# Will this change to a Trainium2 kernel pass its check?

The kernel runs 3 model parts in a row (loftr, citri, dsdec) on the 8 cores of one Trainium2 chip. It is written with Tile and Bass and kept as a source tree under src/, which a build step joins into one file. The check builds it, runs it in the instruction-level simulator with the race detector on, and compares the outputs with a reference. The source before the change passes.

## The change

~~~diff
--- a/src/citri/conv.py
+++ b/src/citri/conv.py
@@ -1,13 +1,7 @@
 from src.citri.config import CONV_N, FIRST, OWN_IN, OWN_OUT, TAPS
 from src.common.ops import OP, spread
 BANKS = (0, 1, 7)
-def diagonals(k, n, b):
-    k.nc.vector.wait_ge(k.act, n.act)
-    k.nc.vector.wait_ge(k.pool, 2)
-    for j in range(TAPS):
-        k.nc.vector.tensor_scalar(k.a.diag[:, b, j, :], k.a.ident[:], k.a.vc2[:, j * 8 + b:j * 8 + b + 1], None, OP.mult).then_inc(k.dve, 1)
-    return n._replace(dve=n.dve + TAPS)
-def diagonals_on_pool(k, n, blocks, act):
+def diagonals(k, n, blocks, act):
     k.nc.gpsimd.wait_ge(k.act, act)
     for b in blocks:
         taps = k.a.vc2[:, 0:88].rearrange("p (j b) -> p j b", b=8)[:, :, b]
@@ -16,17 +10,15 @@
     return n._replace(pool=n.pool + len(blocks))
 def edges(k, n):
     nc, a = k.nc, k.a
-    nc.gpsimd.wait_ge(k.act, n.act)
-    nc.gpsimd.wait_ge(k.dve, n.dve)
+    for engine, sem, first, m, e in ((nc.vector, k.dve, 128, 5, 2), (nc.gpsimd, k.pool, 122, 6, 3)):
+        engine.wait_ge(k.act, n.act)
+        engine.wait_ge(k.dve, n.dve)
+        engine.tensor_scalar(a.y0c[:, :, first:first + m], a.y0c[:, :, first:first + m], a.edge[:, e:e + 1], None, OP.mult).then_inc(sem, 1)
     at = 0
     for first, m in (*OWN_IN, (150, 32)):
         nc.gpsimd.tensor_copy(a.y0o[:, :, at:at + m], a.y0c[:, :, first:first + m]).then_inc(k.pool, 1)
         at += m
-    nc.vector.wait_ge(k.act, n.act)
-    nc.vector.wait_ge(k.dve, n.dve)
-    for first, m, e in ((128, 5, 2), (122, 6, 3)):
-        nc.vector.tensor_scalar(a.y0c[:, :, first:first + m], a.y0c[:, :, first:first + m], a.edge[:, e:e + 1], None, OP.mult).then_inc(k.dve, 1)
-    return n._replace(dve=n.dve + 2, pool=n.pool + 3)
+    return n._replace(dve=n.dve + 1, pool=n.pool + 4)
 def run(k, n):
     nc, a = k.nc, k.a
     for b in range(8):
--- a/src/citri/load.py
+++ b/src/citri/load.py
@@ -1,5 +1,5 @@
 from src.common import consts, stream
-WUP, WDOWN, WSQ, WEX = 6, (10, 11, 14, 15), 12, 13
+WUP, WDOWN, WSQ, WEX = 4, (8, 9, 12, 13), 10, 11
 PIECES = ((0, 6), (6, 8), (8, 12), (12, 16))
 def second(k, start, counts):
     a, ins = k.a, k.ins
@@ -13,7 +13,8 @@
     consts.rows(k.nc.gpsimd, k.small[2], k.a.vr2b, [k.ins["citri_" + v] for v in ("g_a0", "b_a0", "b_up0", "b_down0", "b_sq0", "b_ex0", "ls0")])
 def taps(k, n):
     k.nc.tensor.wait_ge(k.small[1], 16)
-    return consts.turn(k, n, k.a.vr2, 88, 6, k.a.vc2[:, 0:88])
+    k.nc.tensor.wait_ge(k.act, n.act)
+    return consts.turn(k, n, k.a.vr2, 88, 0, k.a.vc2[:, 0:88])
 def columns(k, n):
     k.nc.tensor.wait_ge(k.small[2], 112)
     n = consts.turn(k, n, k.a.vr2b, 57, 2, k.a.vc2[:, 88:145])
--- a/src/citri/norm.py
+++ b/src/citri/norm.py
@@ -1,6 +1,6 @@
 from src.citri import conv
 from src.citri.config import VEC
-from src.common import norms
+from src.common import consts, norms
 def run(k, n, pe):
     nc, a = k.nc, k.a
     for i, (engine, copy, sem) in enumerate(((nc.scalar, nc.scalar.copy, k.act), (nc.vector, nc.vector.tensor_copy, k.dve), (nc.scalar, nc.scalar.copy, k.act))):
@@ -8,13 +8,16 @@
         for src, b, c, m in conv.parts(a, i):
             copy(a.ub[:, b, c], src).then_inc(sem, 1)
     n = n._replace(act=n.act + 4, dve=n.dve + 2)
+    consts.warm(k, 2, 8)
     nc.tensor.wait_ge(k.act, n.act)
     nc.tensor.wait_ge(k.dve, n.dve)
     n = norms.mean(k, n, a.ones10[:], 2, 128, [a.ub[:, b, :] for b in range(8)], a.mu2[:])
+    consts.warm(k, 6, 24)
     spans = (slice(0, 3), slice(3, 6), slice(6, 8))
     n = norms.center(k, n, [(src, a.c2[:, b, c], a.mu2[:, c], m) for i in range(3) for src, b, c, m in conv.parts(a, i)],
                      [(a.c2[:, s, :], a.c2q[:, s, :], 2 * i + 2) for i, s in enumerate(spans)])
     n = norms.deviation(k, n, a.ones10[:], 3, 128, [(a.c2q[:, b, :], n.act - 2 + b // 3) for b in range(8)], a.eps[:, 1:2], a.rs3[:])
+    consts.warm(k, 6, 18)
     g, s = VEC["g_a"], VEC["b_a"]
     return norms.scale(k, n, a.c2, a.rs3[:], a.h3, ((0, 1, 2, 3), (4, 5, 6, 7)), a.vc2[:, g:g + 8], a.vc2[:, s:s + 8])
 
--- a/src/common/arena.py
+++ b/src/common/arena.py
@@ -12,8 +12,8 @@
     return out, base
 CONST = [
     ("ident", [128, 128], BF), ("ones5", [128, 128], BF), ("ones10", [128, 128], BF), ("ones11", [128, 128], BF),
-    ("onesrow", [1, 512], BF), ("edge", [128, 4], F32), ("eps", [128, 2], F32), ("brow", [1, 4, 512], BF),
-    ("vr1", [36, 128], BF), ("vc1", [128, 36], F32), ("vr2", [88, 128], BF), ("vr2b", [57, 128], BF), ("vc2", [128, 145], F32),
+    ("e0", [128, 182], BF), ("edge", [128, 4], F32), ("eps", [128, 2], F32), ("brow", [128, 4, 512], BF),
+    ("vr1", [8, 128], BF), ("vr1b", [20, 128], BF), ("vc1", [128, 28], F32), ("vr2", [88, 128], BF), ("vr2b", [57, 128], BF), ("vc2", [128, 145], F32),
     ("vr3", [32, 128], BF), ("vc3", [128, 32], F32), ("turn", [64, 64], BF), ("gc", [6, 512], BF), ("cs", [64, 2], F32), ("csb", [64, 2], BF),
 ]
 ACT1 = [
--- a/src/common/consts.py
+++ b/src/common/consts.py
@@ -4,16 +4,23 @@
 from src.loftr.config import ROWS
 def fixed(k, n):
     nc, a = k.nc, k.a
-    for t, v in ((a.ones5[:], 1 / 512), (a.onesrow[:], 1.0), (a.eps[:, 0:1], 1e-5), (a.eps[:, 1:2], 1e-6), (a.ones10[:], 1 / 1024), (a.ones11[:], 1 / 2048)):
+    for t, v in ((a.ones5[:], 1 / 512), (a.brow[:], 0.0), (a.e0[:], 0.0)):
+        nc.vector.memset(t, v).then_inc(k.dve, 1)
+    nc.vector.wait_ge(k.dve, n.dve + 3)
+    for t, v in ((a.e0[0:1, :], 1.0), (a.eps[:, 0:1], 1e-5), (a.eps[:, 1:2], 1e-6)):
         nc.vector.memset(t, v).then_inc(k.dve, 1)
     nc.gpsimd.memset(a.ident[:], 0.0).then_inc(k.pool, 1)
     nc.gpsimd.wait_ge(k.pool, n.pool + 1)
     nc.gpsimd.affine_select(out=a.ident[:], in_=a.ident[:], compare_op=OP.not_equal, fill=1.0, base=0, pattern=[[-1, 128]], channel_multiplier=1).then_inc(k.pool, 1)
     return n._replace(dve=n.dve + 6, pool=n.pool + 2)
-def warm(k, count):
+def means(k, n):
+    for t, v in ((k.a.ones10[:], 1 / 1024), (k.a.ones11[:], 1 / 2048)):
+        k.nc.vector.memset(t, v).then_inc(k.dve, 1)
+    return n._replace(dve=n.dve + 2)
+def warm(k, bank, count):
     for i in range(count):
-        k.nc.tensor.matmul(k.a.f32(3)[:, 0:128], k.a.ones5[:], k.a.ones5[:], start=True, stop=True)
-def edges(k, pid):
+        k.nc.tensor.matmul(k.a.f32(bank)[:, 0:128], k.a.ones5[:], k.a.ones5[:], start=True, stop=True)
+def edges(k, engine, pid):
     table = np.ones((8, 128, 4), np.float32)
     own = np.zeros(256, np.float32)
     for first, count, before, after in ROWS:
@@ -22,7 +29,7 @@
     table[0, :, 2] = 0
     table[7, :, 3] = 0
     masks = k.nc.inline_tensor(table, name="masks")
-    k.nc.scalar.dma_start(out=k.a.edge[:], in_=masks[bass.ds(pid, 1), :, :].rearrange("o p f -> (o p) f")).then_inc(k.small[4], 16)
+    engine.dma_start(out=k.a.edge[:], in_=masks[bass.ds(pid, 1), :, :].rearrange("o p f -> (o p) f")).then_inc(k.small[4], 16)
 def rows(engine, sem, tile, vectors):
     at = 0
     for v in vectors:
--- a/src/common/kernel.py
+++ b/src/common/kernel.py
@@ -9,7 +9,7 @@
         self.a = Arena(tc.nc)
         self.pe, self.act, self.dve, self.pool = (tc.alloc_semaphore(f"at_{n}") for n in Counts._fields)
         self.ring = [tc.alloc_semaphore(f"ring{i}") for i in range(RING)]
-        self.small = [tc.alloc_semaphore(f"small{i}") for i in range(8)]
+        self.small = [tc.alloc_semaphore(f"small{i}") for i in range(11)]
         self.fin = [tc.alloc_semaphore(f"fin{i}") for i in range(9)]
         self.mark = [tc.alloc_semaphore(f"mark{i}") for i in range(8)]
 def close(k, n, fin):
--- a/src/dsdec/load.py
+++ b/src/dsdec/load.py
@@ -1,6 +1,6 @@
 from src.common import consts
 from src.common.ops import OP
-WQ, WKV, WUK, LAT, ROT, WGATE, WUV, WO, WUP, WDOWN = 16, 17, 18, 19, 22, 23, 24, 28, 29, 30
+WQ, WKV, WUK, LAT, ROT, WGATE, WUV, WO, WUP, WDOWN = 14, 15, 16, 17, 20, 21, 22, 26, 27, 28
 def vectors(k):
     a, ins, pool = k.a, k.ins, k.nc.gpsimd
     consts.rows(pool, k.small[3], a.vr3, [ins["dsdec_g_a"], ins["dsdec_g_m"]])
--- a/src/loftr/kv.py
+++ b/src/loftr/kv.py
@@ -1,41 +1,36 @@
-from src.common import stream
 from src.common.ops import AF, OP
 from src.loftr.config import TILES
-from src.loftr.load import WK, WV
-def project(k, n):
+KEYS, VALUES = (2, 3), (6, 7)
+def project(k, n, t, h):
     nc, a = k.nc, k.a
-    nc.tensor.wait_ge(k.dve, 2)
-    for i, (w, load, row, bank) in enumerate(((a.wk, WK, 0, 2), (a.wv, WV, 1, 4))):
-        for t, (first, m) in enumerate(TILES):
-            out = a.f32(bank + t)[:m, :]
-            nc.tensor.matmul(out, a.onesrow[0:1, 0:m], a.brow[0:1, row, :], start=True, stop=False)
-            if i == t == 0:
-                nc.tensor.wait_ge(k.act, n.act)
-                nc.tensor.wait_ge(k.dve, n.dve)
-            if t == 0:
-                stream.wait(nc.tensor, k, load)
-            for b in range(4):
-                ins = nc.tensor.matmul(out, a.hT[:, b, first:first + m], w[:, b, :], start=False, stop=b == 3)
-            ins.then_inc(k.pe, 1)
-    return n._replace(pe=n.pe + 4)
-def activate(k, n):
+    first, m = TILES[t]
+    for i, (w, sem, bank) in enumerate(((a.wk, k.small[8], KEYS[t]), (a.wv, k.small[9], VALUES[t]))):
+        out = a.f32(bank)[:m, :]
+        nc.tensor.wait_ge(sem, 32)
+        nc.tensor.matmul(out, a.e0[:, 0:m], a.brow[:, i, :], start=True, stop=False)
+        for b in range(4):
+            if i == 0:
+                nc.tensor.wait_ge(*((k.act, h.act - (5, 1)[t] + b) if b < 2 else (k.dve, h.dve - (4, 1)[t] + b - 2)))
+            ins = nc.tensor.matmul(out, a.hT[:, b, first:first + m], w[:, b, :], start=False, stop=b == 3)
+        ins.then_inc(k.pe, 1)
+    return n._replace(pe=n.pe + 2)
+def activate(k, n, pe):
     nc, a = k.nc, k.a
     nc.vector.wait_ge(k.small[4], 16)
     nc.scalar.wait_ge(k.small[4], 16)
     for t, (first, m) in enumerate(TILES):
         nc.vector.tensor_copy(a.vv[:m, t, :, 64:65], a.edge[:m, t:t + 1].unsqueeze(1).broadcast_to([m, 4, 1])).then_inc(k.dve, 1)
     for t, (first, m) in enumerate(TILES):
-        nc.vector.wait_ge(k.pe, n.pe - 3 + t)
-        nc.vector.tensor_scalar(a.neg[:m, t, :], a.f32(2 + t)[:m, :], 0.0, None, OP.min).then_inc(k.dve, 1)
-    for t, (first, m) in enumerate(TILES):
-        p = a.f32(2 + t)[:m, :]
-        nc.scalar.wait_ge(k.dve, n.dve + 3 + t)
+        p = a.f32(KEYS[t])[:m, :]
+        nc.vector.wait_ge(k.pe, pe[t] - 1)
+        nc.vector.tensor_scalar(a.neg[:m, t, :], p, 0.0, None, OP.min).then_inc(k.dve, 1)
+        nc.scalar.wait_ge(k.dve, n.dve + 2 * t + 3)
         nc.scalar.activation(out=a.ek[:m, t, :], in_=a.neg[:m, t, :], func=AF.Exp).then_inc(k.act, 1)
         nc.vector.wait_ge(k.act, n.act + 3 * t + 1)
         nc.vector.scalar_tensor_tensor(a.kk[:m, t, :], p, 0.0, a.ek[:m, t, :], OP.max, OP.add).then_inc(k.dve, 1)
-        v = a.f32(4 + t)[:m, :].rearrange("p (g c) -> p g c", g=4)
+        v = a.f32(VALUES[t])[:m, :].rearrange("p (g c) -> p g c", g=4)
         mask = a.edge[:m, t:t + 1]
-        nc.scalar.wait_ge(k.pe, n.pe - 1 + t)
+        nc.scalar.wait_ge(k.pe, pe[t])
         nc.scalar.activation(out=a.vv[:m, t, :, 0:64], in_=v[:, :, 0:64], func=AF.Copy, scale=mask).then_inc(k.act, 1)
         nc.scalar.activation(out=a.vv[:m, t, :, 65:129], in_=v[:, :, 64:128], func=AF.Copy, scale=mask).then_inc(k.act, 1)
     return n._replace(act=n.act + 6, dve=n.dve + 6)
--- a/src/loftr/load.py
+++ b/src/loftr/load.py
@@ -1,29 +1,31 @@
 import concourse.bass as bass
 from src.common import consts, stream
-WK, WV, WQ, WO, WMUP, WMDOWN = range(6)
-def weights(k, names):
+WQ, WO, WMUP, WMDOWN = range(4)
+def weights(k, *names):
     tiles = dict(w_k=k.a.wk, w_v=k.a.wv, w_q=k.a.wq, w_o=k.a.wo, w_mup=k.a.wmup, w_mdown=k.a.wmdown)
     return [(tiles[name][:], k.ins["loftr_" + name].rearrange("(b p) c -> p b c", p=128), ()) for name in names]
 def start(k):
-    a, ins = k.a, k.ins
-    x, pid = ins["loftr_x"], k.nc.scalar.partition_id()
+    a, ins, sp, act = k.a, k.ins, k.nc.sync, k.nc.scalar
+    x, pid = ins["loftr_x"], sp.partition_id()
+    def bias(engine, sem, i, name):
+        engine.dma_start(out=a.brow[0:1, i, :], in_=ins["loftr_" + name].rearrange("(o c) -> o c", o=1)).then_inc(sem, 16)
     for at, tile, first, n in ((pid * 116 + 90, 0, 0, 128), ((pid * 12 + 91) % 96, 1, 0, 5), (pid * 12, 1, 5, 17), (pid * 32 + 1024, 1, 22, 32)):
-        k.nc.scalar.dma_start(out=a.x[first:first + n, tile, :], in_=x[bass.ds(at, n), :]).then_inc(k.small[5 + tile], 16)
-    consts.edges(k, pid)
-    sp, sem = k.nc.sync, k.small[0]
-    def bias(i, name):
-        sp.dma_start(out=a.brow[0:1, i, :], in_=ins["loftr_" + name].rearrange("(o c) -> o c", o=1)).then_inc(sem, 16)
-    stream.run(k, WK, weights(k, ["w_k"]))
-    consts.rows(sp, sem, a.vr1, [ins["loftr_g_a"], ins["loftr_b_a"]])
-    bias(0, "b_k")
-    bias(1, "b_v")
-    stream.run(k, WV, weights(k, ["w_v"]))
-    bias(2, "b_q")
-    consts.rows(sp, sem, a.vr1[8:], [ins["loftr_" + v] for v in ("g_m", "b_m", "b_mup", "b_mdown")])
-    bias(3, "b_o")
-    stream.run(k, WQ, weights(k, ["w_q", "w_o", "w_mup", "w_mdown"]))
+        sp.dma_start(out=a.x[first:first + n, tile, :], in_=x[bass.ds(at, n), :]).then_inc(k.small[5 + tile], 16)
+    consts.edges(k, sp, pid)
+    consts.rows(act, k.small[0], a.vr1, [ins["loftr_g_a"], ins["loftr_b_a"]])
+    act.wait_ge(k.dve, 2)
+    for i, (sem, w, b) in enumerate(((k.small[8], "w_k", "b_k"), (k.small[9], "w_v", "b_v"))):
+        ((out, src, _),) = weights(k, w)
+        act.dma_start(out=out, in_=src).then_inc(sem, 16)
+        bias(act, sem, i, b)
+    act.preload_act_table_set("natural_log_exp_and_others")
+    sp.wait_ge(k.dve, 2)
+    bias(sp, k.small[7], 2, "b_q")
+    bias(sp, k.small[7], 3, "b_o")
+    stream.run(k, WQ, weights(k, "w_q"))
+    consts.rows(sp, k.small[7], a.vr1b, [ins["loftr_" + v] for v in ("g_m", "b_m", "b_mup", "b_mdown")])
+    stream.run(k, WO, weights(k, "w_o", "w_mup", "w_mdown"))
 def columns(k, n):
-    k.nc.tensor.wait_ge(k.small[0], 160)
-    k.nc.tensor.wait_ge(k.pool, 2)
-    return consts.turn(k, n, k.a.vr1, 28, 7, k.a.vc1[:, 0:28])
+    k.nc.tensor.wait_ge(k.small[7], 96)
+    return consts.turn(k, n, k.a.vr1b, 20, 4, k.a.vc1[:, 8:28])
 
--- a/src/loftr/mlp.py
+++ b/src/loftr/mlp.py
@@ -1,4 +1,4 @@
-from src.common import norms, stream
+from src.common import consts, norms, stream
 from src.common.ops import AF, OP
 from src.loftr.config import NP, VEC
 from src.loftr.load import WMDOWN, WMUP
@@ -10,12 +10,15 @@
     nc.scalar.wait_ge(k.pe, n.pe)
     nc.scalar.copy(a.x1b[:, 2:4, :], half[1]).then_inc(k.act, 1)
     n = n._replace(act=n.act + 1, dve=n.dve + 1)
+    consts.warm(k, 1, 6)
     nc.tensor.wait_ge(k.act, n.act)
     nc.tensor.wait_ge(k.dve, n.dve)
     n = norms.mean(k, n, a.ones5[:], 7, NP, [a.x1b[:, b, :] for b in range(4)], a.mu1[:])
+    consts.warm(k, 1, 16)
     n = norms.center(k, n, [(half[h], a.c1[:, 2 * h:2 * h + 2, :], a.mu1[:], 2) for h in range(2)],
                      [(a.c1[:, 2 * h:2 * h + 2, :], a.c1q[:, 2 * h:2 * h + 2, :], h + 1) for h in range(2)])
     n = norms.deviation(k, n, a.ones5[:], 0, NP, [(a.c1q[:, b, :], n.act - 1 + b // 2) for b in range(4)], a.eps[:, 0:1], a.rs2[:])
+    consts.warm(k, 1, 16)
     return norms.scale(k, n, a.c1, a.rs2[:], a.h2, ((0, 1), (2, 3)), a.vc1[:, VEC["g_m"]:VEC["g_m"] + 4], a.vc1[:, VEC["b_m"]:VEC["b_m"] + 4])
 def up(k, n):
     nc, a = k.nc, k.a
@@ -35,6 +38,7 @@
 def down(k, n):
     nc, a = k.nc, k.a
     stream.wait(nc.tensor, k, WMDOWN)
+    nc.scalar.preload_act_table_set("natural_log_exp_and_others")
     for o in range(4):
         at = (o % 2) * NP
         out = a.f32(5 + o // 2)[:, at:at + NP]
--- a/src/loftr/norm.py
+++ b/src/loftr/norm.py
@@ -1,33 +1,51 @@
+from src.common import consts
 from src.common.ops import AF, OP
-from src.loftr.config import NP, TILES, VEC
+from src.loftr.config import TILES, VEC
 def run(k, n):
     nc, a = k.nc, k.a
-    for t, (first, m) in enumerate(TILES):
+    g, s = VEC["g_a"], VEC["b_a"]
+    def stats(t, m):
+        at = n.dve + 3 * t
         nc.vector.wait_ge(k.small[5 + t], (16, 48)[t])
         nc.vector.bn_stats(out=a.st1[:m, t, :], in_=a.x[:m, t, :]).then_inc(k.dve, 1)
-        nc.vector.wait_ge(k.dve, n.dve + 2 * t + 1)
+        nc.vector.wait_ge(k.dve, at + 1)
         nc.vector.bn_aggr(out=a.mv1[:m, t, :], in_=a.st1[:m, t, :]).then_inc(k.dve, 1)
-    for t, (first, m) in enumerate(TILES):
-        nc.scalar.wait_ge(k.dve, n.dve + 2 * t + 2)
+        nc.scalar.wait_ge(k.dve, at + 2)
         nc.scalar.activation(out=a.rs1[:m, t:t + 1], in_=a.mv1[:m, t, 1:2], func=AF.Ln, bias=a.eps[:m, 0:1]).then_inc(k.act, 1)
-        nc.scalar.wait_ge(k.act, n.act + 2 * t + 1)
+        nc.scalar.wait_ge(k.act, n.act + 5 * t + 1)
         nc.scalar.activation(out=a.rs1[:m, t:t + 1], in_=a.rs1[:m, t:t + 1], func=AF.Exp, scale=-0.5).then_inc(k.act, 1)
-        nc.vector.wait_ge(k.act, n.act + 2 * t + 2)
+    def rows(t, m):
+        nc.vector.wait_ge(k.act, n.act + 5 * t + 2)
         nc.vector.tensor_scalar(a.xh[:m, t, :], a.x[:m, t, :], a.mv1[:m, t, 0:1], a.rs1[:m, t:t + 1], OP.subtract, OP.mult).then_inc(k.dve, 1)
-        nc.tensor.wait_ge(k.dve, n.dve + 5 + t)
+        nc.tensor.wait_ge(k.dve, n.dve + 5 * t + 3)
         for b in range(4):
-            at = (b % 2) * NP + first
-            ins = nc.tensor.transpose(a.bf(b // 2)[:, at:at + m], a.xh[:m, t, b * 128:b * 128 + 128], a.ident[:m, :m])
+            ins = nc.tensor.transpose(a.bf(4 * t + b // 2)[:, b % 2 * 128:b % 2 * 128 + m], a.xh[:m, t, b * 128:b * 128 + 128], a.ident[:m, :m])
         ins.then_inc(k.pe, 1)
-    g, s = VEC["g_a"], VEC["b_a"]
+    def blocks(t, first, m, half):
+        for b in (2 * half, 2 * half + 1):
+            src = a.bf(4 * t + half)[:, b % 2 * 128:b % 2 * 128 + m]
+            out, gain, bias = a.hT[:, b, first:first + m], a.vc1[:, g + b:g + b + 1], a.vc1[:, s + b:s + b + 1]
+            if half == 0:
+                nc.scalar.activation(out=out, in_=src, func=AF.Identity, scale=gain, bias=bias).then_inc(k.act, 1)
+            else:
+                nc.vector.tensor_scalar(out, src, gain, bias, OP.mult, OP.add).then_inc(k.dve, 1)
+    (f0, m0), (f1, m1) = TILES
+    stats(0, m0)
+    nc.tensor.wait_ge(k.small[0], 32)
+    nc.tensor.wait_ge(k.pool, 2)
+    consts.turn(k, n, a.vr1, 8, 7, a.vc1[:, 0:8])
+    rows(0, m0)
     nc.scalar.wait_ge(k.pe, n.pe + 2)
+    nc.scalar.wait_ge(k.act, n.act + 3)
+    blocks(0, f0, m0, 0)
+    stats(1, m1)
     nc.vector.wait_ge(k.pe, n.pe + 2)
-    nc.vector.wait_ge(k.act, n.act)
-    for b in range(4):
-        src = a.bf(b // 2)[:, (b % 2) * NP:(b % 2) * NP + NP]
-        if b < 2:
-            nc.scalar.activation(out=a.hT[:, b, :], in_=src, func=AF.Identity, scale=a.vc1[:, g + b:g + b + 1], bias=a.vc1[:, s + b:s + b + 1]).then_inc(k.act, 1)
-        else:
-            nc.vector.tensor_scalar(a.hT[:, b, :], src, a.vc1[:, g + b:g + b + 1], a.vc1[:, s + b:s + b + 1], OP.mult, OP.add).then_inc(k.dve, 1)
-    return n._replace(pe=n.pe + 2, act=n.act + 6, dve=n.dve + 8)
+    nc.vector.wait_ge(k.act, n.act + 3)
+    blocks(0, f0, m0, 1)
+    rows(1, m1)
+    nc.scalar.wait_ge(k.pe, n.pe + 3)
+    blocks(1, f1, m1, 0)
+    nc.vector.wait_ge(k.pe, n.pe + 3)
+    blocks(1, f1, m1, 1)
+    return n._replace(pe=n.pe + 3, act=n.act + 9, dve=n.dve + 10)
 
--- a/src/loftr/oproj.py
+++ b/src/loftr/oproj.py
@@ -10,7 +10,7 @@
         c = slice(b * 128, b * 128 + 128)
         for t, (first, m) in enumerate(TILES):
             add(b, a.x[:m, t, c], a.ident[:m, :m], start=b % 2 == 0 and t == 0, cols=slice(first, first + m))
-        add(b, a.brow[0:1, 3, c], a.onesrow[0:1, 0:NP])
+        add(b, a.brow[:, 3, c], a.e0[:])
     stream.wait(nc.tensor, k, WO)
     for h in range(2):
         nc.tensor.wait_ge(k.dve, n.dve - 1 + h)
--- a/src/loftr/query.py
+++ b/src/loftr/query.py
@@ -5,22 +5,23 @@
 def project(k, n):
     nc, a = k.nc, k.a
     stream.wait(nc.tensor, k, WQ)
+    nc.tensor.wait_ge(k.small[7], 96)
     for h in range(2):
         for b in (2 * h, 2 * h + 1):
-            out = a.f32(6 + h)[:, (b % 2) * NP:(b % 2) * NP + NP]
-            nc.tensor.matmul(out, a.brow[0:1, 2, b * 128:b * 128 + 128], a.onesrow[0:1, 0:NP], start=True, stop=False)
+            out = a.f32(4 + h)[:, (b % 2) * NP:(b % 2) * NP + NP]
+            nc.tensor.matmul(out, a.brow[:, 2, b * 128:b * 128 + 128], a.e0[:], start=True, stop=False)
             for i in range(4):
                 ins = nc.tensor.matmul(out, a.wq[:, i, b * 128:b * 128 + 128], a.hT[:, i, :], start=False, stop=i == 3)
         ins.then_inc(k.pe, 1)
     for h in range(2):
         nc.vector.wait_ge(k.pe, n.pe + h + 1)
-        nc.vector.tensor_scalar(a.neg[:, h, 0:2 * NP], a.f32(6 + h)[:, 0:2 * NP], 0.0, None, OP.min).then_inc(k.dve, 1)
+        nc.vector.tensor_scalar(a.neg[:, h, 0:2 * NP], a.f32(4 + h)[:, 0:2 * NP], 0.0, None, OP.min).then_inc(k.dve, 1)
     for h in range(2):
         ek = a.ek[:, h, 0:2 * NP]
         nc.scalar.wait_ge(k.dve, n.dve + h + 1)
         nc.scalar.activation(out=ek, in_=a.neg[:, h, 0:2 * NP], func=AF.Exp).then_inc(k.act, 1)
         nc.vector.wait_ge(k.act, n.act + h + 1)
-        nc.vector.scalar_tensor_tensor(a.qT[:, 2 * h:2 * h + 2, :].rearrange("p b c -> p (b c)"), a.f32(6 + h)[:, 0:2 * NP], 0.0, ek, OP.max, OP.add).then_inc(k.dve, 1)
+        nc.vector.scalar_tensor_tensor(a.qT[:, 2 * h:2 * h + 2, :].rearrange("p b c -> p (b c)"), a.f32(4 + h)[:, 0:2 * NP], 0.0, ek, OP.max, OP.add).then_inc(k.dve, 1)
     return n._replace(pe=n.pe + 2, act=n.act + 2, dve=n.dve + 4)
 def mix(k, n):
     nc, a = k.nc, k.a
--- a/src/schedule.py
+++ b/src/schedule.py
@@ -15,36 +15,34 @@
     done |= {(k.mark[m], value): k.a.pick(name, "") for m, value, name in ready}
     return k.tc.tile_critical(name=f"section{i}", done=done)
 def first(k):
-    with section(k, 0, "01234567", "ident ones5 ones10 ones11 onesrow eps edge x vr1 brow vc1 xh st1 mv1 rs1 hT neg ek kk vv qT sn sd wk wv wq wo wmup wmdown "
+    with section(k, 0, "01234567", "ident ones5 ones10 ones11 e0 eps edge x vr1 vr1b brow vc1 xh st1 mv1 rs1 hT neg ek kk vv qT sn sd wk wv wq wo wmup wmdown "
                  "vr2 vr2b vc2 gl diag vr3 gc csb", (0, 4, "ssend")):
         load.start(k)
-        k.nc.scalar.preload_act_table_set("natural_log_exp_and_others")
         n = consts.fixed(k, START)
         k.nc.tensor.wait_ge(k.dve, 1)
-        consts.warm(k, 36)
+        consts.warm(k, 3, 60)
         load2.vectors(k)
         load3.vectors(k)
-        n = load.columns(k, n)
+        n = h = norm.run(k, n)
+        n = t0 = kv.project(k, n, 0, h)
         n = taps = load2.taps(k, n)
-        n = norm.run(k, n)
-        n = kv.project(k, n)
-        n = conv.diagonals(k, n, 1)
-        n = kv.activate(k, n)
+        n = t1 = kv.project(k, n, 1, h)
+        n = kv.activate(k, n, (t0.pe, t1.pe))
         n = kv.state(k, n, k.mark[0])
         n = query.project(k, n)
         n = load2.columns(k, n)
-        n = conv.diagonals(k, n, 2)
+        n = load.columns(k, n)
+        n = consts.means(k, n)
         n = state.blank(k, n)
-        n = conv.diagonals_on_pool(k, n, (0,), taps.act)
-        k.nc.tensor.wait_ge(k.dve, n.dve - 11)
-        consts.warm(k, 24)
+        n = conv.diagonals(k, n, (0, 1), taps.act)
+        consts.warm(k, 3, 24)
         close(k, n, k.fin[0])
     return n
 def second(k, n):
-    with section(k, 1, "01234567", "ident onesrow eps edge sall sn sd qT neg mixT x brow wo x1b mu1 c1 c1q rs2 h2 vc1 vc2 diag wmup hid1 wmdown wup wdown wsq wex y0c y0o ones5 "
+    with section(k, 1, "01234567", "ident e0 ones5 eps edge sall sn sd qT neg mixT x brow wo x1b mu1 c1 c1q rs2 h2 vc1 vc2 diag wmup hid1 wmdown wup wdown wsq wex y0c y0o "
                  "vr3 vc3 csb cs turn"):
         n = load3.columns(k, n)
-        n = conv.diagonals_on_pool(k, n, (3, 4, 5, 6), 0)
+        n = conv.diagonals(k, n, range(2, 8), 0)
         n = t = state.total(k, n)
         n = query.mix(k, n)
         q = n
@@ -52,14 +50,13 @@
         n = mlp.norm(k, n)
         n = u = mlp.up(k, n)
         n = load3.turn(k, n)
-        n = conv.diagonals(k, n, 7)
         n = mlp.down(k, n)
         stream.run(k, load2.WUP, load2.second(k, t.pe, (q.pe, o.pe, u.pe, n.pe)))
         n = conv.edges(k, n)
         close(k, n, k.fin[1])
     return n
 def third(k, n):
-    with section(k, 2, "01234567", "ident eps diag y0c y0o y0r ub mu2 ones10 c2 c2q rs3 h3 vc2 wup hid2 wdown yT ysum ysb wsq wq3 wkv wuk wukT lat latT qs qpad",
+    with section(k, 2, "01234567", "ident eps diag y0c y0o y0r ub mu2 ones10 c2 c2q rs3 h3 vc2 wup hid2 wdown yT ysum ysb wsq wq3 wkv wuk wukT lat latT qs qpad ones5",
                  (1, 3, "e2s")):
         n = c = conv.run(k, n)
         n = t = out.turn(k, n)
~~~

## Review

The change moves PSUM banks, semaphores, stream load numbers and biases in section 0 and beyond. In which order does section 0 of src/schedule.py run the stages, and which tiles and banks does it hold?

~~~text
$ cat -n src/schedule.py | sed -n '1,80p'
1	from src.citri import conv, ffn, gate
2	from src.citri import load as load2
3	from src.citri import norm as norm2
4	from src.citri import out as out2
5	from src.common import consts, exchange, softmax, stream
6	from src.common.kernel import CLOSERS, START, close
7	from src.dsdec import attend, cache, final, latent
8	from src.dsdec import ffn as ffn3
9	from src.dsdec import load as load3
10	from src.dsdec import query as query3
11	from src.dsdec.config import SCALE
12	from src.loftr import kv, load, mlp, norm, oproj, out, query, state
13	def section(k, i, banks, names, *ready):
14	    done = {(k.fin[i], CLOSERS): k.a.pick(names, banks)}
15	    done |= {(k.mark[m], value): k.a.pick(name, "") for m, value, name in ready}
16	    return k.tc.tile_critical(name=f"section{i}", done=done)
17	def first(k):
18	    with section(k, 0, "01234567", "ident ones5 ones10 ones11 onesrow eps edge x vr1 brow vc1 xh st1 mv1 rs1 hT neg ek kk vv qT sn sd wk wv wq wo wmup wmdown "
19	                 "vr2 vr2b vc2 gl diag vr3 gc csb", (0, 4, "ssend")):
20	        load.start(k)
21	        k.nc.scalar.preload_act_table_set("natural_log_exp_and_others")
22	        n = consts.fixed(k, START)
23	        k.nc.tensor.wait_ge(k.dve, 1)
24	        consts.warm(k, 36)
25	        load2.vectors(k)
26	        load3.vectors(k)
27	        n = load.columns(k, n)
28	        n = taps = load2.taps(k, n)
29	        n = norm.run(k, n)
30	        n = kv.project(k, n)
31	        n = conv.diagonals(k, n, 1)
32	        n = kv.activate(k, n)
33	        n = kv.state(k, n, k.mark[0])
34	        n = query.project(k, n)
35	        n = load2.columns(k, n)
36	        n = conv.diagonals(k, n, 2)
37	        n = state.blank(k, n)
38	        n = conv.diagonals_on_pool(k, n, (0,), taps.act)
39	        k.nc.tensor.wait_ge(k.dve, n.dve - 11)
40	        consts.warm(k, 24)
41	        close(k, n, k.fin[0])
42	    return n
43	def second(k, n):
44	    with section(k, 1, "01234567", "ident onesrow eps edge sall sn sd qT neg mixT x brow wo x1b mu1 c1 c1q rs2 h2 vc1 vc2 diag wmup hid1 wmdown wup wdown wsq wex y0c y0o ones5 "
45	                 "vr3 vc3 csb cs turn"):
46	        n = load3.columns(k, n)
47	        n = conv.diagonals_on_pool(k, n, (3, 4, 5, 6), 0)
48	        n = t = state.total(k, n)
49	        n = query.mix(k, n)
50	        q = n
51	        n = o = oproj.run(k, n)
52	        n = mlp.norm(k, n)
53	        n = u = mlp.up(k, n)
54	        n = load3.turn(k, n)
55	        n = conv.diagonals(k, n, 7)
56	        n = mlp.down(k, n)
57	        stream.run(k, load2.WUP, load2.second(k, t.pe, (q.pe, o.pe, u.pe, n.pe)))
58	        n = conv.edges(k, n)
59	        close(k, n, k.fin[1])
60	    return n
61	def third(k, n):
62	    with section(k, 2, "01234567", "ident eps diag y0c y0o y0r ub mu2 ones10 c2 c2q rs3 h3 vc2 wup hid2 wdown yT ysum ysb wsq wq3 wkv wuk wukT lat latT qs qpad",
63	                 (1, 3, "e2s")):
64	        n = c = conv.run(k, n)
65	        n = t = out.turn(k, n)
66	        n = norm2.run(k, n, c.pe)
67	        n = load3.blank(k, n)
68	        n = ffn.up(k, n)
69	        stream.run(k, load3.WQ, load3.early(k))
70	        n = out.copy(k, n, t.pe)
71	        n = ffn.down(k, n)
72	        n = gate.squeeze(k, n, k.mark[1])
73	        n = cache.keys(k, n)
74	        n = cache.latents(k, n, 0, ((3, 5, 7), (4, 6, 1)), ((k.act, n.act), (k.dve, n.dve)))
75	        close(k, n, k.fin[2])
76	    return n
77	def fourth(k, n):
78	    with section(k, 3, "01234567", "ident eps e2r sq sqb vc2 gl wex x3f x3 yT y0o y1T y1r x3q xg vc3 r3 r3c ones10 wq3 wkv qn qr turn wukT lat rot latT rotT wgate wupg",
79	                 (2, 1, "kvs"), (3, 2, "qs")):
80	        n = e = gate.excite(k, n)
~~~

Section 0 holds all eight banks. Which columns, bank and counts do turn, rows and the unchanged lines of src/common/consts.py use?

~~~text
$ cat -n src/common/consts.py | sed -n '1,37p'
1	import concourse.bass as bass
2	import numpy as np
3	from src.common.ops import AF, OP
4	from src.loftr.config import ROWS
5	def fixed(k, n):
6	    nc, a = k.nc, k.a
7	    for t, v in ((a.ones5[:], 1 / 512), (a.onesrow[:], 1.0), (a.eps[:, 0:1], 1e-5), (a.eps[:, 1:2], 1e-6), (a.ones10[:], 1 / 1024), (a.ones11[:], 1 / 2048)):
8	        nc.vector.memset(t, v).then_inc(k.dve, 1)
9	    nc.gpsimd.memset(a.ident[:], 0.0).then_inc(k.pool, 1)
10	    nc.gpsimd.wait_ge(k.pool, n.pool + 1)
11	    nc.gpsimd.affine_select(out=a.ident[:], in_=a.ident[:], compare_op=OP.not_equal, fill=1.0, base=0, pattern=[[-1, 128]], channel_multiplier=1).then_inc(k.pool, 1)
12	    return n._replace(dve=n.dve + 6, pool=n.pool + 2)
13	def warm(k, count):
14	    for i in range(count):
15	        k.nc.tensor.matmul(k.a.f32(3)[:, 0:128], k.a.ones5[:], k.a.ones5[:], start=True, stop=True)
16	def edges(k, pid):
17	    table = np.ones((8, 128, 4), np.float32)
18	    own = np.zeros(256, np.float32)
19	    for first, count, before, after in ROWS:
20	        own[first + before:first + count - after] = 1
21	    table[:, :, 0], table[:, :, 1] = own[:128], own[128:]
22	    table[0, :, 2] = 0
23	    table[7, :, 3] = 0
24	    masks = k.nc.inline_tensor(table, name="masks")
25	    k.nc.scalar.dma_start(out=k.a.edge[:], in_=masks[bass.ds(pid, 1), :, :].rearrange("o p f -> (o p) f")).then_inc(k.small[4], 16)
26	def rows(engine, sem, tile, vectors):
27	    at = 0
28	    for v in vectors:
29	        flat = v.rearrange("(r c) -> r c", c=128) if len(v.shape) == 1 else v.rearrange("j (b c) -> (j b) c", c=128)
30	        engine.dma_start(out=tile[at:at + flat.shape[0], :], in_=flat).then_inc(sem, 16)
31	        at += flat.shape[0]
32	def turn(k, n, rows, count, bank, out):
33	    nc, a = k.nc, k.a
34	    nc.tensor.transpose(a.bf(bank)[:, 0:count], rows[0:count, :], a.ident[0:count, 0:count]).then_inc(k.pe, 1)
35	    nc.scalar.wait_ge(k.pe, n.pe + 1)
36	    nc.scalar.activation(out=out, in_=a.bf(bank)[:, 0:count], func=AF.Copy).then_inc(k.act, 1)
37	    return n._replace(pe=n.pe + 1, act=n.act + 1)
~~~

consts.turn, lines 32 to 37, puts no wait on the tensor engine before its transpose, so each caller must order the bank it overwrites. Hazards so far: loftr columns turning into bank 4 after query.project uses it, with only citri columns between them, taps into bank 0, small[7] counts. What does src/citri/load.py wait for before its turns?

~~~text
$ cat -n src/citri/load.py | sed -n '1,22p'
1	from src.common import consts, stream
2	WUP, WDOWN, WSQ, WEX = 6, (10, 11, 14, 15), 12, 13
3	PIECES = ((0, 6), (6, 8), (8, 12), (12, 16))
4	def second(k, start, counts):
5	    a, ins = k.a, k.ins
6	    up, down = (ins[f"citri_w_{v}0"].rearrange("(b p) c -> p b c", p=128) for v in ("up", "down"))
7	    ups = [(a.wup[:, 2 * i:2 * i + 2, :], up[:, 2 * i:2 * i + 2, :], ((k.pe, start),)) for i in range(4)]
8	    downs = [(a.wdown[:, lo:hi, :], down[:, lo:hi, :], ((k.pe, at),)) for (lo, hi), at in zip(PIECES, counts)]
9	    squeeze = [(a.wsq[:], ins["citri_w_sq0"].rearrange("(b p) c -> p b c", p=128), ()), (a.wex[:], ins["citri_w_ex0"][:, :], ())]
10	    return ups + downs[:2] + squeeze + downs[2:]
11	def vectors(k):
12	    consts.rows(k.nc.gpsimd, k.small[1], k.a.vr2, [k.ins["citri_taps0"]])
13	    consts.rows(k.nc.gpsimd, k.small[2], k.a.vr2b, [k.ins["citri_" + v] for v in ("g_a0", "b_a0", "b_up0", "b_down0", "b_sq0", "b_ex0", "ls0")])
14	def taps(k, n):
15	    k.nc.tensor.wait_ge(k.small[1], 16)
16	    return consts.turn(k, n, k.a.vr2, 88, 6, k.a.vc2[:, 0:88])
17	def columns(k, n):
18	    k.nc.tensor.wait_ge(k.small[2], 112)
19	    n = consts.turn(k, n, k.a.vr2b, 57, 2, k.a.vc2[:, 88:145])
20	    k.nc.scalar.wait_ge(k.act, n.act)
21	    k.nc.scalar.mul(k.a.gl[:, 0, :], k.a.vc2[:, 137:145], 0.5).then_inc(k.act, 1)
22	    return n._replace(act=n.act + 1)
~~~

citri columns, lines 17 to 22, waits on the tensor engine for small[2] at 112 only, then turns into bank 2. Which vector and scalar accesses to the query bank does src/loftr/query.py leave pending when project returns, and does the tensor engine wait for them there?

~~~text
$ cat -n src/loftr/query.py | sed -n '1,43p'
1	from src.common import stream
2	from src.common.ops import AF, OP
3	from src.loftr.config import NP
4	from src.loftr.load import WQ
5	def project(k, n):
6	    nc, a = k.nc, k.a
7	    stream.wait(nc.tensor, k, WQ)
8	    for h in range(2):
9	        for b in (2 * h, 2 * h + 1):
10	            out = a.f32(6 + h)[:, (b % 2) * NP:(b % 2) * NP + NP]
11	            nc.tensor.matmul(out, a.brow[0:1, 2, b * 128:b * 128 + 128], a.onesrow[0:1, 0:NP], start=True, stop=False)
12	            for i in range(4):
13	                ins = nc.tensor.matmul(out, a.wq[:, i, b * 128:b * 128 + 128], a.hT[:, i, :], start=False, stop=i == 3)
14	        ins.then_inc(k.pe, 1)
15	    for h in range(2):
16	        nc.vector.wait_ge(k.pe, n.pe + h + 1)
17	        nc.vector.tensor_scalar(a.neg[:, h, 0:2 * NP], a.f32(6 + h)[:, 0:2 * NP], 0.0, None, OP.min).then_inc(k.dve, 1)
18	    for h in range(2):
19	        ek = a.ek[:, h, 0:2 * NP]
20	        nc.scalar.wait_ge(k.dve, n.dve + h + 1)
21	        nc.scalar.activation(out=ek, in_=a.neg[:, h, 0:2 * NP], func=AF.Exp).then_inc(k.act, 1)
22	        nc.vector.wait_ge(k.act, n.act + h + 1)
23	        nc.vector.scalar_tensor_tensor(a.qT[:, 2 * h:2 * h + 2, :].rearrange("p b c -> p (b c)"), a.f32(6 + h)[:, 0:2 * NP], 0.0, ek, OP.max, OP.add).then_inc(k.dve, 1)
24	    return n._replace(pe=n.pe + 2, act=n.act + 2, dve=n.dve + 4)
25	def mix(k, n):
26	    nc, a = k.nc, k.a
27	    for h in range(2):
28	        for i, (w, bank) in enumerate(((a.sd, 3), (a.sn, 1))):
29	            if h == 0:
30	                nc.tensor.wait_ge(k.act, n.act - 1 + i)
31	                nc.tensor.wait_ge(k.dve, n.dve - 1 + i)
32	            for g in (2 * h, 2 * h + 1):
33	                ins = nc.tensor.matmul(a.f32(bank + h)[:, (g % 2) * NP:(g % 2) * NP + NP], w[:, g, :], a.qT[:, g, :], start=True, stop=True)
34	            ins.then_inc(k.pe, 1)
35	        den = a.neg[:, h, 0:2 * NP]
36	        nc.scalar.wait_ge(k.pe, n.pe + 2 * h + 1)
37	        nc.scalar.activation(out=den, in_=a.f32(3 + h)[:, 0:2 * NP], func=AF.Ln, bias=a.eps[:, 1:2]).then_inc(k.act, 1)
38	        nc.scalar.wait_ge(k.act, n.act + 2 * h + 1)
39	        nc.scalar.activation(out=den, in_=den, func=AF.Exp, scale=-1.0).then_inc(k.act, 1)
40	        nc.vector.wait_ge(k.pe, n.pe + 2 * h + 2)
41	        nc.vector.wait_ge(k.act, n.act + 2 * h + 2)
42	        nc.vector.tensor_tensor(a.mixT[:, 2 * h:2 * h + 2, :].rearrange("p b c -> p (b c)"), a.f32(1 + h)[:, 0:2 * NP], den, OP.mult).then_inc(k.dve, 1)
43	    return n._replace(pe=n.pe + 4, act=n.act + 4, dve=n.dve + 2)
~~~

query.py lines 15 to 24 leave vector reads of both query banks pending, and project itself adds no tensor wait after them; with the change these banks are 4 and 5. How does state in src/loftr/kv.py, which runs before, wait for activate, and which banks does it write?

~~~text
$ cat -n src/loftr/kv.py | sed -n '1,57p'
1	from src.common import stream
2	from src.common.ops import AF, OP
3	from src.loftr.config import TILES
4	from src.loftr.load import WK, WV
5	def project(k, n):
6	    nc, a = k.nc, k.a
7	    nc.tensor.wait_ge(k.dve, 2)
8	    for i, (w, load, row, bank) in enumerate(((a.wk, WK, 0, 2), (a.wv, WV, 1, 4))):
9	        for t, (first, m) in enumerate(TILES):
10	            out = a.f32(bank + t)[:m, :]
11	            nc.tensor.matmul(out, a.onesrow[0:1, 0:m], a.brow[0:1, row, :], start=True, stop=False)
12	            if i == t == 0:
13	                nc.tensor.wait_ge(k.act, n.act)
14	                nc.tensor.wait_ge(k.dve, n.dve)
15	            if t == 0:
16	                stream.wait(nc.tensor, k, load)
17	            for b in range(4):
18	                ins = nc.tensor.matmul(out, a.hT[:, b, first:first + m], w[:, b, :], start=False, stop=b == 3)
19	            ins.then_inc(k.pe, 1)
20	    return n._replace(pe=n.pe + 4)
21	def activate(k, n):
22	    nc, a = k.nc, k.a
23	    nc.vector.wait_ge(k.small[4], 16)
24	    nc.scalar.wait_ge(k.small[4], 16)
25	    for t, (first, m) in enumerate(TILES):
26	        nc.vector.tensor_copy(a.vv[:m, t, :, 64:65], a.edge[:m, t:t + 1].unsqueeze(1).broadcast_to([m, 4, 1])).then_inc(k.dve, 1)
27	    for t, (first, m) in enumerate(TILES):
28	        nc.vector.wait_ge(k.pe, n.pe - 3 + t)
29	        nc.vector.tensor_scalar(a.neg[:m, t, :], a.f32(2 + t)[:m, :], 0.0, None, OP.min).then_inc(k.dve, 1)
30	    for t, (first, m) in enumerate(TILES):
31	        p = a.f32(2 + t)[:m, :]
32	        nc.scalar.wait_ge(k.dve, n.dve + 3 + t)
33	        nc.scalar.activation(out=a.ek[:m, t, :], in_=a.neg[:m, t, :], func=AF.Exp).then_inc(k.act, 1)
34	        nc.vector.wait_ge(k.act, n.act + 3 * t + 1)
35	        nc.vector.scalar_tensor_tensor(a.kk[:m, t, :], p, 0.0, a.ek[:m, t, :], OP.max, OP.add).then_inc(k.dve, 1)
36	        v = a.f32(4 + t)[:m, :].rearrange("p (g c) -> p g c", g=4)
37	        mask = a.edge[:m, t:t + 1]
38	        nc.scalar.wait_ge(k.pe, n.pe - 1 + t)
39	        nc.scalar.activation(out=a.vv[:m, t, :, 0:64], in_=v[:, :, 0:64], func=AF.Copy, scale=mask).then_inc(k.act, 1)
40	        nc.scalar.activation(out=a.vv[:m, t, :, 65:129], in_=v[:, :, 64:128], func=AF.Copy, scale=mask).then_inc(k.act, 1)
41	    return n._replace(act=n.act + 6, dve=n.dve + 6)
42	def state(k, n, mark):
43	    nc, a = k.nc, k.a
44	    nc.tensor.wait_ge(k.dve, n.dve)
45	    nc.tensor.wait_ge(k.act, n.act)
46	    for h in range(2):
47	        for g in (2 * h, 2 * h + 1):
48	            out = a.f32(h)[:, (g % 2) * 129:(g % 2) * 129 + 129]
49	            for t, (first, m) in enumerate(TILES):
50	                ins = nc.tensor.matmul(out, a.kk[:m, t, g * 128:g * 128 + 128], a.vv[:m, t, g, :], start=t == 0, stop=t == 1)
51	        ins.then_inc(k.pe, 1)
52	        p = a.f32(h)[:, 0:258].rearrange("p (g c) -> p g c", g=2)
53	        nc.scalar.wait_ge(k.pe, n.pe + h + 1)
54	        nc.scalar.activation(out=a.ssend[0:64, 2 * h:2 * h + 2, :], in_=p[0:64, :, 0:65], func=AF.Copy).then_inc(mark, 1)
55	        nc.vector.wait_ge(k.pe, n.pe + h + 1)
56	        nc.vector.tensor_copy(a.ssend[64:128, 2 * h:2 * h + 2, :], p[64:128, :, 64:129]).then_inc(mark, 1)
57	    return n._replace(pe=n.pe + 2)
~~~

kv.py lines 42 to 45 make the tensor engine wait for the end of activate, so banks 2, 3, 6 and 7 of kv are free for later turns; nothing there covers the later query bank 4. The diff of kernel.py shows 8 small semaphores, 11 after the change. Which lines of src/ use small, onesrow, brow, stream calls, warm or ones11 beyond the changed ones?

~~~text
$ grep -rnE 'small\[|onesrow|brow|stream\.(run|wait)|warm\(|ones11|ones10' src
src/citri/norm.py:13:    n = norms.mean(k, n, a.ones10[:], 2, 128, [a.ub[:, b, :] for b in range(8)], a.mu2[:])
src/citri/norm.py:17:    n = norms.deviation(k, n, a.ones10[:], 3, 128, [(a.c2q[:, b, :], n.act - 2 + b // 3) for b in range(8)], a.eps[:, 1:2], a.rs3[:])
src/citri/gate.py:12:    stream.wait(nc.tensor, k, WSQ)
src/citri/gate.py:28:    stream.wait(nc.tensor, k, WEX)
src/citri/ffn.py:15:                    stream.wait(nc.tensor, k, WUP + i // 2)
src/citri/ffn.py:33:                        stream.wait(nc.tensor, k, WDOWN[p])
src/citri/load.py:12:    consts.rows(k.nc.gpsimd, k.small[1], k.a.vr2, [k.ins["citri_taps0"]])
src/citri/load.py:13:    consts.rows(k.nc.gpsimd, k.small[2], k.a.vr2b, [k.ins["citri_" + v] for v in ("g_a0", "b_a0", "b_up0", "b_down0", "b_sq0", "b_ex0", "ls0")])
src/citri/load.py:15:    k.nc.tensor.wait_ge(k.small[1], 16)
src/citri/load.py:18:    k.nc.tensor.wait_ge(k.small[2], 112)
src/schedule.py:18:    with section(k, 0, "01234567", "ident ones5 ones10 ones11 onesrow eps edge x vr1 brow vc1 xh st1 mv1 rs1 hT neg ek kk vv qT sn sd wk wv wq wo wmup wmdown "
src/schedule.py:24:        consts.warm(k, 36)
src/schedule.py:40:        consts.warm(k, 24)
src/schedule.py:44:    with section(k, 1, "01234567", "ident onesrow eps edge sall sn sd qT neg mixT x brow wo x1b mu1 c1 c1q rs2 h2 vc1 vc2 diag wmup hid1 wmdown wup wdown wsq wex y0c y0o ones5 "
src/schedule.py:57:        stream.run(k, load2.WUP, load2.second(k, t.pe, (q.pe, o.pe, u.pe, n.pe)))
src/schedule.py:62:    with section(k, 2, "01234567", "ident eps diag y0c y0o y0r ub mu2 ones10 c2 c2q rs3 h3 vc2 wup hid2 wdown yT ysum ysb wsq wq3 wkv wuk wukT lat latT qs qpad",
src/schedule.py:69:        stream.run(k, load3.WQ, load3.early(k))
src/schedule.py:78:    with section(k, 3, "01234567", "ident eps e2r sq sqb vc2 gl wex x3f x3 yT y0o y1T y1r x3q xg vc3 r3 r3c ones10 wq3 wkv qn qr turn wukT lat rot latT rotT wgate wupg",
src/schedule.py:84:        stream.run(k, load3.LAT + 2, load3.fourth(k, (k.pe, e.pe)))
src/schedule.py:97:        stream.run(k, load3.WUV, load3.fifth(k, (k.dve, p.dve)))
src/schedule.py:100:        n = latent.run(k, n, k.small[7])
src/schedule.py:116:        n = attend.context(k, n, k.small[7])
src/schedule.py:135:        stream.run(k, load3.WDOWN, load3.down(k, (k.pe, n.pe)))
src/schedule.py:139:    with section(k, 6, "235", "oall x3 xn xnq vc3 xg2 ones11 eps r4 wgate wupg gt ut tt", (6, 1, "hid3")):
src/common/arena.py:14:    ("ident", [128, 128], BF), ("ones5", [128, 128], BF), ("ones10", [128, 128], BF), ("ones11", [128, 128], BF),
src/common/arena.py:15:    ("onesrow", [1, 512], BF), ("edge", [128, 4], F32), ("eps", [128, 2], F32), ("brow", [1, 4, 512], BF),
src/common/consts.py:7:    for t, v in ((a.ones5[:], 1 / 512), (a.onesrow[:], 1.0), (a.eps[:, 0:1], 1e-5), (a.eps[:, 1:2], 1e-6), (a.ones10[:], 1 / 1024), (a.ones11[:], 1 / 2048)):
src/common/consts.py:13:def warm(k, count):
src/common/consts.py:25:    k.nc.scalar.dma_start(out=k.a.edge[:], in_=masks[bass.ds(pid, 1), :, :].rearrange("o p f -> (o p) f")).then_inc(k.small[4], 16)
src/loftr/norm.py:6:        nc.vector.wait_ge(k.small[5 + t], (16, 48)[t])
src/loftr/query.py:7:    stream.wait(nc.tensor, k, WQ)
src/loftr/query.py:11:            nc.tensor.matmul(out, a.brow[0:1, 2, b * 128:b * 128 + 128], a.onesrow[0:1, 0:NP], start=True, stop=False)
src/loftr/kv.py:11:            nc.tensor.matmul(out, a.onesrow[0:1, 0:m], a.brow[0:1, row, :], start=True, stop=False)
src/loftr/kv.py:16:                stream.wait(nc.tensor, k, load)
src/loftr/kv.py:23:    nc.vector.wait_ge(k.small[4], 16)
src/loftr/kv.py:24:    nc.scalar.wait_ge(k.small[4], 16)
src/loftr/mlp.py:22:    stream.wait(nc.tensor, k, WMUP)
src/loftr/mlp.py:37:    stream.wait(nc.tensor, k, WMDOWN)
src/loftr/load.py:11:        k.nc.scalar.dma_start(out=a.x[first:first + n, tile, :], in_=x[bass.ds(at, n), :]).then_inc(k.small[5 + tile], 16)
src/loftr/load.py:13:    sp, sem = k.nc.sync, k.small[0]
(64 lines in all)
~~~

The grep shows small[7] passed to latent.run at schedule.py line 100 and attend.context at line 116, while the change adds 96 to it from load.start: a new hazard of shared counts. How does src/dsdec/latent.py increment and wait on that semaphore, and with which value?

~~~text
$ cat -n src/dsdec/latent.py | sed -n '1,27p'
1	from src.common.ops import AF, OP
2	from src.dsdec.config import NEW
3	def run(k, n, sent):
4	    nc, a = k.nc, k.a
5	    kv = a.kvall[:].rearrange("b r c -> b (r c)")
6	    nc.scalar.activation(out=a.latn[:, 0:512], in_=kv[:, 0:512], func=AF.Square, accum_out=a.lsq[:, 0:1]).then_inc(k.act, 1)
7	    nc.scalar.wait_ge(k.act, n.act + 1)
8	    nc.scalar.activation(out=a.lsq[:, 1:2], in_=a.lsq[:, 0:1], func=AF.Ln, scale=1 / 512, bias=a.eps[0:6, 1:2]).then_inc(k.act, 1)
9	    nc.scalar.wait_ge(k.act, n.act + 2)
10	    nc.scalar.activation(out=a.lsq[:, 2:3], in_=a.lsq[:, 1:2], func=AF.Exp, scale=-0.5).then_inc(k.act, 1)
11	    nc.vector.wait_ge(k.act, n.act + 3)
12	    nc.vector.scalar_tensor_tensor(a.latn[:, 0:512], kv[:, 0:512], a.lsq[:, 2:3], a.gc[:], OP.mult, OP.mult).then_inc(k.dve, 1)
13	    nc.scalar.wait_ge(k.dve, n.dve + 1)
14	    nc.scalar.dma_start(out=a.lat0[:], in_=a.latn[:, 0:512]).then_inc(sent, 16)
15	    nc.tensor.transpose(a.bf(0)[0:64, 24:30], kv[:, 512:576], a.ident[0:6, 0:6])
16	    nc.tensor.wait_ge(k.dve, n.dve + 1)
17	    for c in range(4):
18	        ins = nc.tensor.transpose(a.bf(0)[:, c * 6:c * 6 + 6], a.latn[:, c * 128:c * 128 + 128], a.ident[0:6, 0:6])
19	    ins.then_inc(k.pe, 1)
20	    nc.vector.wait_ge(k.pe, n.pe + 1)
21	    nc.vector.tensor_copy(a.krt[:], a.bf(0)[0:64, 24:30]).then_inc(k.dve, 1)
22	    nc.tensor.wait_ge(k.dve, n.dve + 2)
23	    nc.tensor.matmul(a.f32(1)[0:64, 0:6], a.turn[:], a.krt[:], start=True, stop=True).then_inc(k.pe, 1)
24	    nc.vector.tensor_copy(a.latT[:, :, :, NEW], a.bf(0)[:, 0:24].rearrange("p (c b) -> p b c", c=4)).then_inc(k.dve, 1)
25	    nc.vector.wait_ge(k.pe, n.pe + 2)
26	    nc.vector.tensor_copy(a.rotT[:, :, NEW], a.f32(1)[0:64, 0:6]).then_inc(k.dve, 1)
27	    return n._replace(pe=n.pe + 2, act=n.act + 3, dve=n.dve + 4)
~~~

latent.py line 14 adds 16 to the passed semaphore when the store of lat0 from latn ends; lat0 is then read elsewhere. What does attend.context wait for on small[7], and what does it read afterwards?

~~~text
$ cat -n src/dsdec/attend.py | sed -n '1,66p'
1	from src.common import softmax, stream
2	from src.dsdec.config import NEW, PAST, SCALE, SPANS
3	from src.dsdec.load import WUV
4	BANKS = ((4, 5), (6, 7))
5	def pack(k, n):
6	    for h, (copy, sem) in enumerate(((k.nc.vector.tensor_copy, k.dve), (k.nc.scalar.copy, k.act))):
7	        src = k.a.qall[:].rearrange("p r (c h) b -> p h c b r", h=2)[:, h]
8	        copy(k.a.qpad[:].rearrange("p c b (r h) -> p h c b r", h=2)[:, h, :, :, 0:8], src).then_inc(sem, 1)
9	    return n._replace(act=n.act + 1, dve=n.dve + 1)
10	def spans(k, t):
11	    return [k.a.f32(BANKS[t][s])[0:96, 0:m] for s, (at, m) in enumerate(SPANS)]
12	def scores(k, n, t, s):
13	    nc, a = k.nc, k.a
14	    at, m = SPANS[s]
15	    for c in range(5):
16	        for i in range(3):
17	            b, p = 3 * t + i, 128 if c < 4 else 64
18	            keys = a.latT[:, b, c, at:at + m] if c < 4 else a.rotT[:, b, at:at + m]
19	            ins = nc.tensor.matmul(a.f32(BANKS[t][s])[32 * i:32 * i + 32, 0:m], a.qpad[0:p, c, b, :], keys, start=c == 0, stop=c == 4)
20	    ins.then_inc(k.pe, 1)
21	    return n._replace(pe=n.pe + 1)
22	def weights(k, n, t, dve):
23	    return softmax.powers(k, n, spans(k, t), [k.a.P[:, t, at:at + m] for at, m in SPANS], k.a.smx[:, t, :], SCALE, dve)
24	def turn(k, n, t, dve):
25	    nc, a = k.nc, k.a
26	    bank = a.bf(2 + t)
27	    nc.tensor.wait_ge(k.dve, dve)
28	    for j, at in enumerate(PAST):
29	        nc.tensor.transpose(bank[:, j * 96:j * 96 + 96], a.P[:, t, at:at + 128], a.ident[0:96, 0:96])
30	    nc.tensor.transpose(bank[0:1, 384:480], a.P[:, t, NEW:NEW + 1], a.ident[0:96, 0:96]).then_inc(k.pe, 1)
31	    engine, copy, sem = ((nc.vector, nc.vector.tensor_copy, k.dve), (nc.scalar, nc.scalar.copy, k.act))[t]
32	    engine.wait_ge(k.pe, n.pe + 1)
33	    copy(a.PT[:, t, 0:4, :].rearrange("p j c -> p (j c)"), bank[:, 0:384]).then_inc(sem, 1)
34	    copy(a.PT[0:1, t, 4, :], bank[0:1, 384:480]).then_inc(sem, 1)
35	    return n._replace(pe=n.pe + 1, **({"act": n.act + 2} if t else {"dve": n.dve + 2}))
36	def context(k, n, new):
37	    nc, a = k.nc, k.a
38	    nc.tensor.wait_ge(new, 16)
39	    for t in range(2):
40	        nc.tensor.wait_ge(k.act if t else k.dve, n.act if t else n.dve)
41	        for c in range(4):
42	            for i in range(3):
43	                b, col = 3 * t + i, slice(32 * i, 32 * i + 16)
44	                out = a.f32(c // 2)[:, (c % 2) * 96 + b * 16:(c % 2) * 96 + b * 16 + 16]
45	                for j in range(4):
46	                    nc.tensor.matmul(out, a.lat[:, b, j, c * 128:c * 128 + 128], a.PT[:, t, j, col], start=j == 0, stop=False)
47	                ins = nc.tensor.matmul(out, a.lat0[0:1, b, c * 128:c * 128 + 128], a.PT[0:1, t, 4, col], start=False, stop=True)
48	            if t and c % 2:
49	                ins.then_inc(k.pe, 1)
50	    for h, (engine, copy, sem) in enumerate(((nc.scalar, nc.scalar.copy, k.act), (nc.vector, nc.vector.tensor_copy, k.dve))):
51	        engine.wait_ge(k.pe, n.pe + h + 1)
52	        copy(a.ctxT[:, 2 * h:2 * h + 2, :].rearrange("p c n -> p (c n)"), a.f32(h)[:, 0:192]).then_inc(sem, 1)
53	    return n._replace(pe=n.pe + 2, act=n.act + 1, dve=n.dve + 1)
54	def mix(k, n, mark):
55	    nc, a = k.nc, k.a
56	    for b in range(4):
57	        stream.wait(nc.tensor, k, WUV + b)
58	    nc.tensor.wait_ge(k.act, n.act)
59	    nc.tensor.wait_ge(k.dve, n.dve)
60	    for h in range(16):
61	        for c in range(4):
62	            ins = nc.tensor.matmul(a.f32(2)[:, h * 6:h * 6 + 6], a.wuv[:, c, h * 128:h * 128 + 128], a.ctxT[:, c, h:96:16], start=c == 0, stop=c == 3)
63	    ins.then_inc(k.pe, 1)
64	    nc.vector.wait_ge(k.pe, n.pe + 1)
65	    nc.vector.tensor_copy(a.mixs[:].rearrange("p h b -> p (h b)"), a.f32(2)[:, 0:96]).then_inc(mark, 1)
66	    return n._replace(pe=n.pe + 1)
~~~

attend.py line 38 waits for small[7] at 16 only, and line 47 reads lat0; with the change 96 can already stand there from load.start, so that wait no longer covers the store of latent.py line 14. Do schedule.py lines 94 to 120 put a section end or another wait between latent.run and attend.context that orders the store of lat0?

~~~text
$ cat -n src/schedule.py | sed -n '80,138p'
80	        n = e = gate.excite(k, n)
81	        n = gate.forward(k, n)
82	        n = query3.norm(k, n)
83	        n = load3.pads(k, n)
84	        stream.run(k, load3.LAT + 2, load3.fourth(k, (k.pe, e.pe)))
85	        n = q = query3.project(k, n, k.mark[2])
86	        n = query3.absorb(k, n, k.mark[3])
87	        n = o = out2.own(k, n)
88	        n = cache.latents(k, n, 3, ((2, 3, 4), (5, 6, 0)), ((k.act, q.act), (k.dve, q.dve), (k.mark[2], 1), (k.mark[3], 2)))
89	        n = cache.rotary(k, n, (7, 3, 5))
90	        n = out2.turn(k, n, o.dve)
91	        close(k, n, k.fin[3])
92	    return n
93	def fifth(k, n):
94	    with section(k, 4, "01234567", "ident eps qall qpad kvall latn lsq gc krt turn latT rotT lat0 P smx PT lat ctxT wuv wo3 wupg fall", (4, 1, "mixs")) as here:
95	        n = final.blank(k, n)
96	        n = p = attend.pack(k, n)
97	        stream.run(k, load3.WUV, load3.fifth(k, (k.dve, p.dve)))
98	        k.nc.tensor.wait_ge(k.act, p.act)
99	        k.nc.tensor.wait_ge(k.dve, p.dve)
100	        n = latent.run(k, n, k.small[7])
101	        at = []
102	        for t in range(2):
103	            for s in (1, 0):
104	                if t == 0 and s == 0:
105	                    k.nc.tensor.wait_ge(k.dve, n.dve)
106	                n = attend.scores(k, n, t, s)
107	            at.append((n.pe, n.pe - 1))
108	        shifted = []
109	        for t in range(2):
110	            n = softmax.shift(k, n, attend.spans(k, t), k.a.smx[:, t, :], SCALE, at[t])
111	            shifted.append(n.dve)
112	        for t in range(2):
113	            n = w = attend.weights(k, n, t, shifted[t])
114	            n = d = softmax.divide(k, n, k.a.P[:, t, :], k.a.smx[:, t, :], w.act)
115	            n = attend.turn(k, n, t, d.dve)
116	        n = attend.context(k, n, k.small[7])
117	        n = attend.mix(k, n, k.mark[4])
118	        close(k, n, k.fin[4])
119	    return n, here
120	def run(k):
121	    n = first(k)
122	    state.gather(k)
123	    n = second(k, n)
124	    n = third(k, n)
125	    gate.gather(k)
126	    y0 = out.send(k)
127	    n = fourth(k, n)
128	    query3.scatter(k)
129	    y1 = out2.send(k)
130	    n, here = fifth(k, n)
131	    exchange.store(k, y0, k.outs[0], here)
132	    ffn3.gather_mix(k)
133	    with section(k, 5, "4", "wo3 mixall wdown3", (5, 1, "os")) as here:
134	        n = ffn3.oproj(k, n, k.mark[5])
135	        stream.run(k, load3.WDOWN, load3.down(k, (k.pe, n.pe)))
136	        close(k, n, k.fin[5])
137	    exchange.store(k, y1, k.outs[1], here)
138	    ffn3.gather_o(k)
~~~

Lines 100 to 116 of schedule.py keep latent.run and attend.context in one section with no wait on the store of lat0, so that hazard stays open in section 4. For the other, the turned columns and the pending vector reads in bank 4 both start at column 0, and 2 * NP gives the width of the reads. What are NP, TILES and VEC in src/loftr/config.py?

~~~text
$ cat -n src/loftr/config.py | sed -n '1,6p'
1	D, HEADS, HD, HID = 512, 8, 64, 1024
2	EPS, EPS_MIX = 1e-5, 1e-6
3	ROWS = ((0, 128, 6, 6), (128, 22, 5, 5), (150, 32, 0, 0))
4	NP = 182
5	TILES = ((0, 128), (128, 54))
6	VEC = dict(g_a=0, b_a=4, g_m=8, b_m=12, b_mup=16, b_mdown=24)
~~~

src/loftr/config.py gives NP 182, so the vector reads columns 0 to 363 of bank 4 and the columns turn writes 20 of its bf16 columns: they overlap. Two hazards remain open: bank 4 in section 0 and small[7] in section 4. Which result does the check give on the changed kernel?

## Verdict

1. The change moves query.project from banks 6 and 7 to 4 and 5, and moves load.columns from before norm.run (bank 7) to after query.project (bank 4). small[7] now also counts six loads.
2. Bank 4: query.py line 23 leaves vector reads of columns 0 to 363 pending (NP 182). On the tensor engine follow the wait for small[2] at 112 (citri/load.py line 18), a turn into bank 2, the wait for small[7] at 96, already met in project, and the turn into bank 4. consts.py line 34 adds no wait. kv.py lines 44 and 45 precede the query. The overlap is unordered: the hazard should fire in section 0.
3. small[7]: latent.py line 14 stores lat0 with it; attend.py line 38 waits for 16, already covered by 96, before line 47 reads lat0. This is also open, but lies in section 4, later.
4. Closed: kv banks by kv.py lines 44 and 45; the taps turn into bank 0 by its new act wait; norm counts sum to pe 3, act 9, dve 10.
5. The earlier fault weighs most, so the likely report is a data race on bank 4.

Forecast: data race.

## The check

~~~text
tile_stack_loftr_citri_dsdec.py: 34 modules, 1348 lines
E   concourse.bass_interp.WorkerRaceCondition: Worker process crashed during simulation: 1 (exit code 1), 2 (exit code 1), 3 (exit code 1), 4 (exit code 1), 5 (exit code 1), 6 (exit code 1), 7 (exit code 1), 8 (exit code 1)
E   Worker 1 raised bass_rust.PsumBankConflict: PSUM bank conflict (core 0): PE WRITE(bank4) and the earlier DVE READ(bank4) both use PSUM bank 4, partitions 0-31, and nothing orders them: the earlier instruction is DVE instruction #25 and engine PE is only synchronized with DVE instructions through #22. Two engines may not access one 2048-byte PSUM bank within the same 32-partition quadrant at the same time, reads included and whether or not their bytes overlap (here partitions 0-127 on DVE and 0-127 on PE): the bank is one single-ported RAM per partition and the hardware does not arbitrate. On trn2 the NEFF runs to completion and NRT reports TRAINIUM_NC_ERROR_TYPE_PSUM_COLLISION (NRT_EXEC_COMPLETED_WITH_ERR, code 1004), a colliding read can return corrupted data and a colliding Activation or DVE write is mostly dropped; measured for every pairing of a PE write, an Activation read or write and a DVE read or write in one block, clean across quadrants and across banks. Order the two with a semaphore wait, or put them on different banks. (neuron-cc's scheduler fences such pairs, in a p
E   Prior Instruction I-484 : DVE TensorScalarPtr wait:S[at_pe]>=11 out=[dt.float32@timed_kernel/neg_120_set:[[1024, 128], [1, 364]]] in=[dt.float32@bank4_set:[[512, 128], [1, 364]], 0] op0=AluOpType.min reverse0=False op1=AluOpType.bypass reverse1=False apply_transpose=False is_tensor_scalar_addr=False is_scalar_tensor_tensor=False is_tensor_tensor_scan=False negate_second_output=False  update:S[at_dve]++1 layer=timed_kernel
E   Current Instruction I-502 :  PE Matmult wait:S[small7]>=96 out=[dt.bfloat16@bank4_set:[[1024, 128], [1, 20]]] in=[dt.bfloat16@timed_kernel/ident_94_set:[[128, 20], [1, 20]], dt.bfloat16@timed_kernel/vr1b_103_set:[[128, 20], [1, 128]]] start_tensor_calc=True stop_tensor_calc=True is_transpose=True tile_size=(32, 128) tile_position=(0, 0)  update:S[at_pe]++1 layer=timed_kernel
E   Prior READ AP: PhysicalAccessPattern(ap=[[512, 128], [1, 364]], offset=0, dtype=dt.float32, dynamic_ap_info=None, memref='bank4', memsetref='bank4_set', shape_register=None, bass_ap=None)
E   Current WRITE AP: PhysicalAccessPattern(ap=[[1024, 128], [1, 20]], offset=0, dtype=dt.bfloat16, dynamic_ap_info=None, memref='bank4', memsetref='bank4_set', shape_register=None, bass_ap=None)
E   Prior Instruction Traceback:
E     File "test_sim_stack_loftr_citri_dsdec.py", line 1161, in test_tile_stack_loftr_citri_dsdec
E       _rtest()
E     File "test_sim_stack_loftr_citri_dsdec.py", line 867, in test_tile_stack_loftr_citri_dsdec
E       _ret = tile_stack_loftr_citri_dsdec_kernel(tc, ins, outs)
E     File "src/main.py:8, in tile_stack_loftr_citri_dsdec_kernel
E       schedule__run(common_kernel__Kernel(tc, ins, outs))
E     File "src/schedule.py:118, in schedule__run
E       n = schedule__first(k)
E     File "src/schedule.py:32, in schedule__first
E       n = loftr_query__project(k, n)
E     File "src/loftr/query.py:18, in loftr_query__project
E       nc.vector.tensor_scalar(a.neg[:, h, 0:2 * loftr_config__NP], a.f32(4 + h)[:, 0:2 * loftr_config__NP], 0.0, None, common_ops__OP.min).then_inc(k.dve, 1)
E   Current Instruction Traceback:
E     File "test_sim_stack_loftr_citri_dsdec.py", line 1161, in test_tile_stack_loftr_citri_dsdec
E       _rtest()
E     File "test_sim_stack_loftr_citri_dsdec.py", line 867, in test_tile_stack_loftr_citri_dsdec
E       _ret = tile_stack_loftr_citri_dsdec_kernel(tc, ins, outs)
E     File "src/main.py:8, in tile_stack_loftr_citri_dsdec_kernel
E       schedule__run(common_kernel__Kernel(tc, ins, outs))
E     File "src/schedule.py:118, in schedule__run
E       n = schedule__first(k)
E     File "src/schedule.py:34, in schedule__first
E       n = loftr_load__columns(k, n)
E     File "src/loftr/load.py:30, in loftr_load__columns
E       return common_consts__turn(k, n, k.a.vr1b, 20, 4, k.a.vc1[:, 8:28])
E     File "src/common/consts.py:41, in common_consts__turn
E       nc.tensor.transpose(a.bf(bank)[:, 0:count], rows[0:count, :], a.ident[0:count, 0:count]).then_inc(k.pe, 1)
E   (The other workers' errors are in this exception's `raised`, and on stderr.)
1 failed
~~~

## Finding the cause

The check gives a PsumBankConflict on bank 4 between the vector read of query.py line 18 and the transpose of load.columns: the tensor engine knows the vector count only through instruction 22, the reader is 25. Bank 6 was last read by activate, and kv.state waits for that. Does the kernel pass, or does the open small[7] hazard show, once columns turns in bank 6?

The message names PE WRITE(bank4), the transpose of vr1b at src/loftr/load.py line 30, against the DVE READ(bank4) at src/loftr/query.py line 18. The change puts query.project into banks 4 and 5 and runs load.columns after it with bank 4. Before that transpose the tensor engine waits for small[2] at 112 and small[7] at 96, and for no vector count newer than the wait of kv.state on the end of activate. The detector says so: PE is synchronized through DVE instruction 22, the reader is 25. The line that set it off is the turn into bank 4 in load.columns. Bank 6 held the values of kv tile 0; the waits at the start of kv.state cover its readers, and query.project no longer uses it.

~~~diff
--- a/src/loftr/load.py
+++ b/src/loftr/load.py
@@ -27,5 +27,5 @@
     stream.run(k, WO, weights(k, "w_o", "w_mup", "w_mdown"))
 def columns(k, n):
     k.nc.tensor.wait_ge(k.small[7], 96)
-    return consts.turn(k, n, k.a.vr1b, 20, 4, k.a.vc1[:, 8:28])
+    return consts.turn(k, n, k.a.vr1b, 20, 6, k.a.vc1[:, 8:28])
 
~~~

The bank 4 conflict should be gone and section 0 should complete. The run likely stops later, in section 4, with a race on lat0 or on small[7], because attend.context waits for 16 on a semaphore that already stands at 96. That hazard has a cause of its own.

~~~text
tile_stack_loftr_citri_dsdec.py: 34 modules, 1348 lines
E   concourse.bass_interp.WorkerRaceCondition: Worker process crashed during simulation: 1 (exit code 1), 2 (exit code 1), 3 (exit code 1), 4 (exit code 1), 5 (exit code 1), 6 (exit code 1), 7 (exit code 1), 8 (exit code 1)
E   Worker 1 raised bass_rust.RaceCondition: Single-core race (core 0)
E   READ(timed_kernel/lat0_152) without proper synchronization with prior op WRITE(timed_kernel/lat0_152) that updates small7 to 112, but this READ only waited on small7 >= 96. The prior op is SDMA packets on HWDGE queue of Activation (qActDynamicHW) engines 0,1,2,3,4,5 (#6 on engine 0).
E   Prior Instruction I-2572 : ACT DMACopy wait:S[DMAHOSTGEN0_88]>=16 out=[dt.bfloat16@timed_kernel/lat0_152_set:[[3072, 1], [512, 6], [1, 512]]] in=[dt.bfloat16@timed_kernel/latn_150_set:[[576, 6], [1, 1], [1, 512]]] queue=qActDynamicHW mode=Copy oob_is_err=True cce_op=AluOpType.bypass single_packet=False ant_dge_precooked=False  update:S[small7]+=16 layer=timed_kernel
E   Current Instruction I-2701 :  PE Matmult wait:S[mark0]>=4 out=[dt.float32@bank0_set:[[512, 128], [1, 16]]] in=[dt.bfloat16@timed_kernel/PT_156_set+384:[[960, 1], [1, 16]], dt.bfloat16@timed_kernel/lat0_152_set:[[3072, 1], [1, 128]]] start_tensor_calc=False stop_tensor_calc=True tile_size=(32, 128) tile_position=(0, 0)  layer=timed_kernel
E   Prior WRITE AP: PhysicalAccessPattern(ap=[[3072, 1], [512, 6], [1, 512]], offset=0, dtype=dt.bfloat16, dynamic_ap_info=None, memref='timed_kernel/lat0_152', memsetref='timed_kernel/lat0_152_set', shape_register=None, bass_ap=None)
E   Current READ AP: PhysicalAccessPattern(ap=[[3072, 1], [1, 128]], offset=0, dtype=dt.bfloat16, dynamic_ap_info=None, memref='timed_kernel/lat0_152', memsetref='timed_kernel/lat0_152_set', shape_register=None, bass_ap=None)
E   Shadow view of prior WRITE:1576
E   Shadow view of current READ:1685
E   Prior Instruction Traceback:
E     File "test_sim_stack_loftr_citri_dsdec.py", line 1161, in test_tile_stack_loftr_citri_dsdec
E       _rtest()
E     File "test_sim_stack_loftr_citri_dsdec.py", line 867, in test_tile_stack_loftr_citri_dsdec
E       _ret = tile_stack_loftr_citri_dsdec_kernel(tc, ins, outs)
E     File "src/main.py:8, in tile_stack_loftr_citri_dsdec_kernel
E       schedule__run(common_kernel__Kernel(tc, ins, outs))
E     File "src/schedule.py:127, in schedule__run
E       n, here = schedule__fifth(k, n)
E     File "src/schedule.py:97, in schedule__fifth
E       n = dsdec_latent__run(k, n, k.small[7])
E     File "src/dsdec/latent.py:14, in dsdec_latent__run
E       nc.scalar.dma_start(out=a.lat0[:], in_=a.latn[:, 0:512]).then_inc(sent, 16)
E   Current Instruction Traceback:
E     File "test_sim_stack_loftr_citri_dsdec.py", line 1161, in test_tile_stack_loftr_citri_dsdec
E       _rtest()
E     File "test_sim_stack_loftr_citri_dsdec.py", line 867, in test_tile_stack_loftr_citri_dsdec
E       _ret = tile_stack_loftr_citri_dsdec_kernel(tc, ins, outs)
E     File "src/main.py:8, in tile_stack_loftr_citri_dsdec_kernel
E       schedule__run(common_kernel__Kernel(tc, ins, outs))
E     File "src/schedule.py:127, in schedule__run
E       n, here = schedule__fifth(k, n)
E     File "src/schedule.py:113, in schedule__fifth
E       n = dsdec_attend__context(k, n, k.small[7])
E     File "src/dsdec/attend.py:47, in dsdec_attend__context
E       ins = nc.tensor.matmul(out, a.lat0[0:1, b, c * 128:c * 128 + 128], a.PT[0:1, t, 4, col], start=False, stop=True)
E   caused by RuntimeError: in instruction I-2701: OpDebugInfo(OpDebugInfoData { op_name: None, tensorizer_id: None, filename: Some("tile_stack_loftr_citri_dsdec.py"), lineno: Some(611), bass_funcname: Some("dsdec_attend__context"), kernel_name: Some("test_tile_stack_loftr_citri_dsdec:timed_kernel"), 
E   (The other workers' errors are in this exception's `raised`, and on stderr.)
1 failed
~~~

The bank 4 conflict is gone and the small[7] hazard showed: the read of lat0 waited for small[7] at 96 while the store brings it to 112. The grep of the old src/ and the printed change name small 0 to 9 and never 10, which the change allocates. Does the kernel pass once the latent store counts on small[10]?

The message names READ(lat0) at src/dsdec/attend.py line 47 against the WRITE of the store at src/dsdec/latent.py line 14, which takes small7 to 112, while the reader had only waited for 96. The change put six loads of load.start on small[7], two biases and four vectors through consts.rows, 6 * 16 = 96, and query.project waits for that. schedule.py still passes small[7] to latent.run and attend.context, whose wait of 16 counted from zero before. It is now met long before the store is issued, so nothing orders the matmul behind the store. The lines that set it off are the small[7] increments in load.start. The change allocates 11 small semaphores, and small[10] serves nothing else.

~~~diff
--- a/src/schedule.py
+++ b/src/schedule.py
@@ -94,7 +94,7 @@
         stream.run(k, load3.WUV, load3.fifth(k, (k.dve, p.dve)))
         k.nc.tensor.wait_ge(k.act, p.act)
         k.nc.tensor.wait_ge(k.dve, p.dve)
-        n = latent.run(k, n, k.small[7])
+        n = latent.run(k, n, k.small[10])
         at = []
         for t in range(2):
             for s in (1, 0):
@@ -110,7 +110,7 @@
             n = w = attend.weights(k, n, t, shifted[t])
             n = d = softmax.divide(k, n, k.a.P[:, t, :], k.a.smx[:, t, :], w.act)
             n = attend.turn(k, n, t, d.dve)
-        n = attend.context(k, n, k.small[7])
+        n = attend.context(k, n, k.small[10])
         n = attend.mix(k, n, k.mark[4])
         close(k, n, k.fin[4])
     return n, here
~~~

The race on lat0 should be gone, since small[10] starts at 0 and the store of latent.py line 14 is what brings it to the awaited 16. The kernel likely passes; sections after the fourth have not yet run to the end with this change, so a later fault is possible but not expected.

~~~text
tile_stack_loftr_citri_dsdec.py: 34 modules, 1348 lines
Relative error of output 0 in the simulator: 2.847e-03
Relative error of output 1 in the simulator: 3.361e-03
Relative error of output 2 in the simulator: 4.694e-03
1 passed
~~~

The fix was run again with one part left out at a time (lines of the changed kernel):
- src/loftr/load.py:30: needed; without it: E   concourse.bass_interp.WorkerRaceCondition: Worker process crashed during simulation: 1 (exit code 1), 2 (exit code 1), 3 (exit code 1), 4 (exit code 1), 5 (exit code 1), 6 (exit code 1), 7 (exit c
- src/schedule.py:97: needed; without it: E   concourse.bass_interp.DeadlockException: Deadlock detected!
- src/schedule.py:113: needed; without it: E   concourse.bass_interp.WorkerRaceCondition: Worker process crashed during simulation: 1 (exit code 1), 2 (exit code 1), 3 (exit code 1), 4 (exit code 1), 5 (exit code 1), 6 (exit code 1), 7 (exit c

## Why

Two orders were missing. In section 0, load.columns turned vr1b into PSUM bank 4 after query.project, with load2.columns between them; nothing ordered that transpose behind the vector read at src/loftr/query.py line 18. The PsumBankConflict shows the tensor engine synchronized through vector instruction 22, the reader being 25. With only the turn moved to bank 6, the next run reached the second fault: six loads of load.start had brought small[7] to 96, so the wait for 16 in attend.context no longer covered the lat0 store, which takes it to 112. With that store and wait on small[10], the check passed. In these runs, the turn failed in a bank with vector reads left unordered and held in one without, and the lat0 read failed where other loads had raised its semaphore and held where the store alone did.

Read before the verdict: src/schedule.py:1-80, src/common/consts.py:1-37, src/citri/load.py:1-22, src/loftr/query.py:1-43, src/loftr/kv.py:1-57, src/dsdec/latent.py:1-27, src/dsdec/attend.py:1-66, src/schedule.py:80-138, src/loftr/config.py:1-6.
